# Will this change to a Trainium2 kernel pass its check?

The kernel runs 3 model parts in a row (glmedge, zamba, falcon3) on the 8 cores of one Trainium2 chip. It is written with Tile and Bass and kept as a source tree under src/, which a build step joins into one file. The check builds it, runs it in the instruction-level simulator with the race detector on, and compares the outputs with a reference. The source before the change passes.

## The change

~~~diff
--- a/src/common/partial.py
+++ b/src/common/partial.py
@@ -1,8 +1,8 @@
 from src.common import exchange, matmul
-def groups(k, n, b, banks, weights, features, sems):
+def groups(k, n, b, span, banks, weights, features, sems):
     pe, act, dve = sems
     message = k.t.m_part[:, n % 2]
-    for q in range(4):
+    for q in span:
         i = 4 * b + q
         ps, before = k.bank[banks[i % len(banks)]], i - len(banks)
         if before >= 0:
--- a/src/falcon3/tokens.py
+++ b/src/falcon3/tokens.py
@@ -1,7 +1,7 @@
 from src.common import vectors
 from src.common.types import AF, F32, I32, OP
 def emit(k):
-    t, s, ps = k.t, k.s, k.bank[1]
+    t, s, ps = k.t, k.s, k.bank[5][:, 448:480]
     tok = t.x3[:, :, 0:64].rearrange("p m (i two) -> p m i two", two=2)[:, :, :, 1]
     gain = t.vec[:, vectors.FA:vectors.FA + 2].unsqueeze(2).to_broadcast([128, 2, 32])
     halves = lambda a: a.rearrange("p m (h i) -> p h m i", h=2)
@@ -12,9 +12,9 @@
     k.act.wait_ge(s.x3_dve, 2)
     k.act.activation(t.fsq[:], tok, AF.Square).then_inc(s.fx_act, 1)
     k.pe.wait_ge(s.fx_act, 1)
-    k.pe.wait_ge(s.kt_act, 8)
+    k.pe.wait_ge(s.x3_dve, 2)
     for m in range(2):
-        last = k.pe.matmul(ps[:, 0:32], t.ones[:], t.fsq[:, m, :], start=m == 0, stop=m == 1)
+        last = k.pe.matmul(ps, t.ones[:], t.fsq[:, m, :], start=m == 0, stop=m == 1)
     last.then_inc(s.fx_pe, 1)
     k.dve.wait_ge(s.fx_dve, 1)
     k.act.wait_ge(s.fx_pe, 1)
@@ -22,7 +22,7 @@
     for d in range(4):
         to = t.m_x3[:, 2 * d:2 * d + 2, :]
         k.dve.tensor_copy(to[:, :, 0:32].rearrange("p h (m i) -> p h m i", m=2), halves(t.sx[:])).then_inc(s.fx_dve, 1)
-        k.act.copy(to[:, :, 32:64].bitcast(F32), ps[:, 0:32].rearrange("p (h i) -> p h i", h=2)).then_inc(s.fx_act, 1)
+        k.act.copy(to[:, :, 32:64].bitcast(F32), ps.rearrange("p (h i) -> p h i", h=2)).then_inc(s.fx_act, 1)
         k.pool.tensor_copy(to[:, :, 64:96].rearrange("p h (m i) -> p h m i", m=2), halves(tok)).then_inc(s.fx_pool, 1)
     k.pool.wait_ge(s.fx_dve, 5)
     k.pool.wait_ge(s.fx_act, 5)
--- a/src/glmedge/down.py
+++ b/src/glmedge/down.py
@@ -1,18 +1,19 @@
 from src.common import exchange, norm, outputs, partial, stream, vectors
 from src.common.types import AF, OP
 from src.glmedge import plan
-def project(k, b):
+def project(k, b, span):
     t, s = k.t, k.s
-    if b == 0:
+    if (b, span[0]) == (0, 0):
         for i in range(3):
             k.pe.wait_ge(s.full[plan.WD[i]], plan.FULL_WD[i])
         k.pe.wait_ge(s.ffn_dve, 21)
     weights = lambda j: stream.view(k, plan.WD[j // 2], 2, 2048)[:, j % 2, :]
     features = [t.hid[:, j, b * 128:(b + 1) * 128] for j in range(6)]
-    partial.groups(k, b, b, (0, 1, 2, 3), weights, features, (s.down_pe, s.down_act, s.down_dve))
-    k.pool.wait_ge(s.down_act, 2 * b + 2)
-    k.pool.wait_ge(s.down_dve, 2 * b + 2)
-    exchange.send(k, exchange.PART, b, t.m_part[:, b % 2, :, 0:256], s.part_sent[b % 2])
+    partial.groups(k, b, b, span, (0, 1, 2, 3), weights, features, (s.down_pe, s.down_act, s.down_dve))
+    if span[-1] == 3:
+        k.pool.wait_ge(s.down_act, 2 * b + 2)
+        k.pool.wait_ge(s.down_dve, 2 * b + 2)
+        exchange.send(k, exchange.PART, b, t.m_part[:, b % 2, :, 0:256], s.part_sent[b % 2])
 def add(k, b):
     t, s, cols, ps = k.t, k.s, slice(b * 128, (b + 1) * 128), k.bank[6 + b % 2]
     k.pe.wait_ge(s.recv[exchange.PART][b], 16)
@@ -39,7 +40,8 @@
     k.pool.wait_ge(s.x2_dve, 3 * b + 3)
     exchange.send(k, exchange.X2, b, k.t.m_x2[:, b, :], s.sent)
 def store(k, b):
-    k.pe.wait_ge(k.s.bc_act, 7 + b)
+    k.pe.wait_ge(k.s.bc_act, (7, 7, 9)[b])
+    k.pe.wait_ge(k.s.out_act, b)
     k.pe.wait_ge(k.s.x2_dve, 3 * b + 1)
     outputs.turn(k, 0, b, k.t.x2, k.bank[5][:])
     outputs.send(k, 0, b)
--- a/src/schedule.py
+++ b/src/schedule.py
@@ -9,6 +9,7 @@
 from src.zamba import loads as zloads
 from src.zamba import oproj as zoproj
 from src.zamba import prep as zprep
+FRONT, REAR = (0, 1), (2, 3)
 def start(k):
     vectors.gain(k)
     for b in range(3):
@@ -16,7 +17,7 @@
     vectors.angles(k)
     stream.emit(k, loads.first(k))
     vectors.load(k)
-    stream.emit(k, loads.rest(k) + zloads.loads(k) + floads.loads(k) + zloads.last(k) + floads.last(k))
+    stream.emit(k, loads.rest(k) + zloads.early(k) + zloads.gate(k) + floads.loads(k) + floads.last(k))
     k.act.preload_act_table_set(norm.TABLE)
     consts.emit(k)
     prep.gain(k)
@@ -75,32 +76,36 @@
         ffn.project(k, j)
         ffn.activate(k, j)
     zprep.emit(k)
-    for b in range(3):
-        down.project(k, b)
-        if b > 0:
-            down.add(k, b - 1)
-            if b > 1:
-                down.hand_over(k, 0)
+    down.project(k, 0, FRONT + REAR)
+    down.project(k, 1, FRONT + REAR)
+    down.add(k, 0)
+    down.project(k, 2, FRONT)
+    down.hand_over(k, 0)
+    down.project(k, 2, REAR)
+    down.add(k, 1)
 def zamba_front(k):
     project.statistics(k, 0)
-    project.project(k, 0)
+    project.project(k, 0, 0)
+    down.hand_over(k, 1)
+    project.project(k, 0, 1)
     dt.project(k, 0)
     down.add(k, 2)
     down.tell(k)
     project.spread(k, 0)
     project.scale(k, 0)
-    down.hand_over(k, 1)
-    down.store(k, 0)
     project.statistics(k, 1)
+    project.project(k, 1, 0)
     down.hand_over(k, 2)
-    project.project(k, 1)
+    for b in range(2):
+        down.store(k, b)
+    project.project(k, 1, 1)
     dt.project(k, 1)
     project.spread(k, 1)
     project.scale(k, 1)
-    down.store(k, 1)
     zprep.factors(k)
     project.statistics(k, 2)
-    project.project(k, 2)
+    project.project(k, 2, 0)
+    project.project(k, 2, 1)
     dt.project(k, 2)
     dt.softplus(k)
     project.spread(k, 2)
@@ -112,72 +117,73 @@
     dt.turn(k)
     for i in range(4, 6):
         conv.convolve(k, i)
-    project.gate(k, 0, 0)
-    project.gate(k, 0, 1)
     link.products(k)
-def zamba_back(k):
+    for part in range(2):
+        project.gate(k, 0, part)
     for r in range(3):
         link.values(k, r)
+def zamba_back(k):
+    turn = lambda *which: [keys.turn(k, i) for i in which]
     for g in range(2):
         scan.fade(k, 0, g, 0)
-        keys.turn(k, g)
     project.gate_silu(k, 0)
     project.gate(k, 1, 0)
     scan.mix(k, 0, 0)
     scan.mix(k, 0, 1)
     gate.emit(k, 0)
-    for b in range(3):
-        outputs.arrived(k, 0, b)
     scan.fade(k, 1, 0, 0)
     scan.fade(k, 1, 0, 1)
-    keys.turn(k, 2)
+    turn(0, 1)
+    zoproj.project(k, 0, FRONT)
+    gate.sums(k, 0)
+    zoproj.project(k, 0, REAR)
+    for b in range(3):
+        outputs.arrived(k, 0, b)
+    scan.fade(k, 1, 1, 0)
+    turn(2)
+    scan.fade(k, 1, 1, 1)
+    turn(3)
     project.gate(k, 1, 1)
-    scan.fade(k, 1, 1, 0)
-    keys.turn(k, 3)
-    gate.sums(k, 0)
-    zoproj.project(k, 0)
-    scan.fade(k, 1, 1, 1)
     project.gate_silu(k, 1)
-    project.gate(k, 2, 0)
     scan.mix(k, 1, 0)
     scan.mix(k, 1, 1)
     gate.emit(k, 1)
-    keys.turn(k, 4)
-    keys.turn(k, 5)
+    for part in range(2):
+        project.gate(k, 2, part)
+    project.gate_silu(k, 2)
+    zoproj.add(k, 0)
+    turn(4, 5)
+    tokens.emit(k)
     for r in range(3):
         scan.fade(k, 2, 0, r)
-        keys.turn(k, 6 + r)
-    project.gate(k, 2, 1)
+        turn(6 + r)
+    zoproj.project(k, 1, FRONT)
     gate.sums(k, 1)
-    zoproj.project(k, 1)
-    project.gate_silu(k, 2)
-    for b in range(9, 13):
-        keys.turn(k, b)
-    zoproj.add(k, 0)
+    zoproj.project(k, 1, REAR)
+    zoproj.store(k, 0)
+    turn(9, 10, 11, 12)
     scan.mix(k, 2, 0)
-    for b in range(13, 16):
-        keys.turn(k, b)
-    tokens.emit(k)
-    zoproj.store(k, 0)
+    turn(13, 14, 15)
+    fqkv.statistics(k)
+    fqkv.project(k)
+    fqkv.rotate(k)
     for r in range(3):
         scan.fade(k, 2, 1, r)
     scan.mix(k, 2, 1)
     gate.emit(k, 2)
-    fqkv.statistics(k)
-    fqkv.project(k)
-    fqkv.rotate(k)
-    gate.sums(k, 2)
-    zoproj.project(k, 2)
     attend.scores(k)
     attend.softmax(k)
     zoproj.add(k, 1)
+    zoproj.project(k, 2, FRONT)
+    gate.sums(k, 2)
+    attend.turn(k)
+    zoproj.project(k, 2, REAR)
+    attend.mix(k)
+    foproj.project(k)
     zoproj.store(k, 1)
-    attend.turn(k)
-    attend.mix(k)
-    zoproj.add(k, 2)
-    foproj.project(k)
     for b in range(2):
         outputs.arrived(k, 1, b)
+    zoproj.add(k, 2)
     zoproj.store(k, 2)
     final.emit(k)
 def run(tc, ins, outs):
--- a/src/zamba/gate.py
+++ b/src/zamba/gate.py
@@ -30,6 +30,10 @@
     if b == 0:
         k.pe.wait_ge(s.bc_act, 9)
         k.pe.wait_ge(s.out_act, 3)
+    else:
+        k.pe.wait_ge(s.bc_act, 9 + b)
+        k.pe.wait_ge(s.x3_dve, 2 * b - 1)
+        k.pe.wait_ge(s.fx_act, 5)
     norm.partial(k, k.t.gq[:], ps)
     k.dve.wait_ge(s.ss_pe, 7 + b)
     k.dve.wait_ge(s.part_sent[(3 + b) % 2], 16 * ((3 + b) // 2))
--- a/src/zamba/loads.py
+++ b/src/zamba/loads.py
@@ -1,22 +1,23 @@
 import concourse.bass as bass
 from src.common import exchange, stream
 from src.zamba import plan
-def loads(k):
+def _halves(k, slots, of, free):
+    out = []
+    for i, slot in enumerate(slots):
+        to = stream.view(k, slot, 8, 512)
+        out.append((slot, free[i], [(to[:, a:a + 4, :], of[:, 8 * i + a:8 * i + a + 4, :]) for a in (0, 4)]))
+    return out
+def early(k):
     s = k.s
     u, pair = k.ins["zamba_w_u"].rearrange("(k p) c -> p k c", p=128), k.pid // 2
     to = stream.view(k, plan.PG, 16, 128)
     out = [(plan.PG, (s.oproj_pe, 3), [(to[:, :, 64 * i:64 * i + 64], u[:, :, bass.ds(pair * 64 + c, 64)]) for i, c in enumerate((4096, 4352))])]
-    wide = ((plan.V, u[:, :, bass.ds(k.pid * 512, 512)], ((s.qkv_pe, 3), (s.ffn_pe, 3))),
-            (plan.Z, k.ins["zamba_w_z"].rearrange("(k p) c -> p k c", p=128), ((s.recv[exchange.X2][2], 16), None)))
-    for slots, of, free in wide:
-        for i, slot in enumerate(slots):
-            to = stream.view(k, slot, 8, 512)
-            out.append((slot, free[i], [(to[:, a:a + 4, :], of[:, 8 * i + a:8 * i + a + 4, :]) for a in (0, 4)]))
-    return out
-def last(k):
-    of, out = k.ins["zamba_w_o"].rearrange("(j p) c -> p j c", p=128), []
+    out += _halves(k, plan.V, u[:, :, bass.ds(k.pid * 512, 512)], ((s.qkv_pe, 3), (s.ffn_pe, 3)))
+    of = k.ins["zamba_w_o"].rearrange("(j p) c -> p j c", p=128)
     for i, slot in enumerate(plan.O):
         to = stream.view(k, slot, 2, 2048)
-        out.append((slot, None, [(to[:, j], of[:, 2 * i + j]) for j in range(2)]))
+        out.append((slot, (s.ffn_pe, (7, 11)[i]), [(to[:, j], of[:, 2 * i + j]) for j in range(2)]))
     return out
+def gate(k):
+    return _halves(k, plan.Z, k.ins["zamba_w_z"].rearrange("(k p) c -> p k c", p=128), ((k.s.recv[exchange.X2][2], 16), None))
 
--- a/src/zamba/oproj.py
+++ b/src/zamba/oproj.py
@@ -1,15 +1,17 @@
 from src.common import exchange, norm, outputs, partial, stream
 from src.common.types import OP
 from src.zamba import plan
-def project(k, b):
+def project(k, b, span):
     t, s = k.t, k.s
-    if b == 0:
+    if (b, span[0]) == (0, 0):
         for slot in plan.O:
             k.pe.wait_ge(s.full[slot], plan.FULL)
         k.pe.wait_ge(s.lk_act, 3)
     k.pe.wait_ge(s.gt_dve, 4 * b + 4)
     weights = lambda j: stream.view(k, plan.O[j // 2], 2, 2048)[:, j % 2, :]
-    partial.groups(k, 3 + b, b, (6, 7), weights, [t.mg[:, b % 2, j, :] for j in range(4)], (s.zo_pe, s.zo_act, s.zo_dve))
+    partial.groups(k, 3 + b, b, span, (6, 7), weights, [t.mg[:, b % 2, j, :] for j in range(4)], (s.zo_pe, s.zo_act, s.zo_dve))
+    if span[-1] < 3:
+        return
     if b == 0:
         k.pool.wait_ge(s.credit[1], 16)
     k.pool.wait_ge(s.zo_act, 2 * b + 2)
@@ -22,7 +24,7 @@
     k.act.preload_act_table_set(norm.TABLE)
     norm.gathered(k, 9 + b, exchange.sums(k, exchange.ZPART, b), 4096, t.eps5)
     k.pe.wait_ge(s.recv[exchange.ZPART][b], 16)
-    k.pe.wait_ge(s.ss_dve, min(8 + b, 9))
+    k.pe.wait_ge(s.ss_dve, 7 + b)
     k.pe.wait_ge(s.out_act, 3 + b)
     partial.add(k, exchange.ZPART, b, ps[:, 0:256]).then_inc(s.za_pe, 1)
     norm.spread(k, 9 + b, 5, 27 + 3 * b, first=256)
@@ -33,6 +35,7 @@
     k.dve.tensor_tensor(out=t.x3[:, :, cols], in0=t.zy[:], in1=t.x2[:, :, cols], op=OP.add).then_inc(s.x3_dve, 1)
 def store(k, b):
     k.pe.wait_ge(k.s.x3_dve, 2 * b + 2)
+    k.pe.wait_ge(k.s.ss_dve, min(8 + b, 9))
     outputs.turn(k, 1, b, k.t.x3, k.bank[5][:])
     outputs.send(k, 1, b)
 
--- a/src/zamba/project.py
+++ b/src/zamba/project.py
@@ -5,27 +5,29 @@
     return stream.view(k, slots[c // 8], 8, 512)[:, c % 8, cols]
 def _x(k, c, b):
     return exchange.place(k, exchange.X2, b)[:, c // 2, c % 2 * 128:c % 2 * 128 + 128]
-def project(k, b):
+def project(k, b, part):
     s = k.s
-    if b == 0:
-        for slot in (plan.PG, *plan.V):
-            k.pe.wait_ge(s.full[slot], plan.FULL)
-        k.pe.wait_ge(s.down_act, 6)
-        k.pe.wait_ge(s.down_dve, 6)
-    elif b == 2:
-        k.pe.wait_ge(s.zu_dve, 2)
-    k.pe.wait_ge(s.recv[exchange.X2][b], 16)
-    for j in range(4):
+    if part == 0:
+        if b == 0:
+            for slot in (plan.PG, *plan.V):
+                k.pe.wait_ge(s.full[slot], plan.FULL)
+            k.pe.wait_ge(s.down_act, 6)
+            k.pe.wait_ge(s.down_dve, 6)
+        elif b == 2:
+            k.pe.wait_ge(s.zu_dve, 2)
+        k.pe.wait_ge(s.recv[exchange.X2][b], 16)
+    for j in (2 * part, 2 * part + 1):
         matmul.run(k, k.bank[b % 2][:, j * 128:(j + 1) * 128], [(_weights(k, plan.V, c, slice(j * 128, j * 128 + 128)), _x(k, c, b)) for c in range(16)])
-    w = stream.view(k, plan.PG, 16, 128)
-    matmul.run(k, k.bank[2 + b % 2][:, 0:128], [(w[:, c, :], _x(k, c, b)) for c in range(16)]).then_inc(s.zp_pe, 1)
+    if part:
+        w = stream.view(k, plan.PG, 16, 128)
+        matmul.run(k, k.bank[2 + b % 2][:, 0:128], [(w[:, c, :], _x(k, c, b)) for c in range(16)]).then_inc(s.zp_pe, 1)
 def statistics(k, b):
     k.act.wait_ge(k.s.recv[exchange.X2][b], 16)
     k.act.preload_act_table_set(norm.TABLE)
     norm.gathered(k, 6 + b, exchange.sums(k, exchange.X2, b), 2048, k.t.eps5)
 def spread(k, b):
     if b > 0:
-        k.pe.wait_ge(k.s.out_act, b)
+        k.pe.wait_ge(k.s.out_act, 2)
     norm.spread(k, 6 + b, 5, 18 + 3 * b)
 def scale(k, b):
     t, s, cols = k.t, k.s, slice(4 + b * 128, 132 + b * 128)
~~~

## Review

The new token sums take columns 448 to 479 of bank 5. What does src/common/norm.py wait on and increment for the spreads and the gate sums?

~~~text
$ cat -n src/common/norm.py | sed -n '1,60p'
1	from src.common.types import AF, F32
2	TABLE = "natural_log_exp_and_others"
3	PLAN = [
4	    ("ss", "state", 13824, [128, 12], F32), ("rs", "state", 13888, [128, 12], F32), ("eight", "state", 13952, [128, 8], F32),
5	    ("bc", "state", 9216, [128, 6, 128], F32),
6	]
7	def gathered(k, n, parts, width, eps):
8	    k.act.wait_ge(k.s.norm_act, 3 * n - 3)
9	    k.act.activation(k.t.eight[:], parts, AF.Copy, accum_out=k.t.ss[:, n:n + 1]).then_inc(k.s.norm_act, 1)
10	    root(k, slice(n, n + 1), width, eps, 3 * n - 2)
11	def root(k, cols, width, eps, before):
12	    t, s = k.t, k.s
13	    k.act.wait_ge(s.norm_act, before)
14	    k.act.activation(t.rs[:, cols], t.ss[:, cols], AF.Ln, bias=eps[:], scale=1.0 / width).then_inc(s.norm_act, 1)
15	    k.act.wait_ge(s.norm_act, before + 1)
16	    k.act.activation(t.rs[:, cols], t.rs[:, cols], AF.Exp, scale=-0.5).then_inc(s.norm_act, 1)
17	def spread(k, n, bank, ready, count=1, first=0):
18	    t, s, ps = k.t, k.s, k.bank[bank][:, first:first + 128 * count]
19	    k.pe.wait_ge(s.norm_act, ready)
20	    k.pe.wait_ge(s.bc_act, n)
21	    for i in range(count):
22	        last = k.pe.matmul(ps[:, i * 128:(i + 1) * 128], t.rs[:, n + i:n + i + 1].to_broadcast([128, 128]), t.identf[:], start=True, stop=True)
23	    last.then_inc(s.norm_pe, count)
24	    k.act.wait_ge(s.norm_pe, n + count)
25	    k.act.copy(t.bc[:, n % 6:n % 6 + count, :], ps.rearrange("p (i t) -> p i t", i=count)).then_inc(s.bc_act, count)
26	def partial(k, squares, out, last=True):
27	    blocks = squares.shape[1]
28	    for m in range(blocks):
29	        ins = k.pe.matmul(out, squares[:, m, :], k.t.ones[:, 0:1], start=m == 0, stop=m == blocks - 1)
30	    if last:
31	        ins.then_inc(k.s.ss_pe, 1)
32	def attach(k, count, ps, message):
33	    k.dve.wait_ge(k.s.ss_pe, count)
34	    k.dve.tensor_copy(message.bitcast(F32), ps).then_inc(k.s.ss_dve, 1)
~~~

The slot numbers decide which weight loads share memory. Which slots does the plan of src/glmedge name, and which lines there call stream.view or wait on full?

~~~text
$ grep -rnE 'plan\.[A-Z]+|^ *[A-Z][A-Z_]*(, [A-Z_]+)* *= *[\(\[0-9]|full\[' src/glmedge
src/glmedge/down.py:8:            k.pe.wait_ge(s.full[plan.WD[i]], plan.FULL_WD[i])
src/glmedge/down.py:10:    weights = lambda j: stream.view(k, plan.WD[j // 2], 2, 2048)[:, j % 2, :]
src/glmedge/plan.py:2:SCALE = 0.088388348
src/glmedge/plan.py:3:PLAN = [
src/glmedge/plan.py:15:WKV, WQ, WO, WGU, WD = 0, 1, 2, 3, (9, 10, 0)
src/glmedge/plan.py:16:FULL_WD = (32, 32, 64)
src/glmedge/attention.py:23:        k.dve.tensor_scalar(out=t.stat[:, 1, u:u + 1], in0=t.stat[:, 0, u:u + 1], scalar1=-plan.SCALE, scalar2=None, op0=OP.mult).then_inc(s.att_max, 1)
src/glmedge/attention.py:25:        k.act.activation(t.p[:, u, :n], k.bank[6 + h][:, :n], AF.Exp, bias=t.stat[:, 1, u:u + 1], scale=plan.SCALE, accum_out=t.stat[:, 2, u:u + 1]).then_inc(s.att_act, 1)
src/glmedge/ffn.py:4:BLOCK_BANKS = (4, 6, 7)
src/glmedge/ffn.py:18:        k.pe.wait_ge(s.full[plan.WGU], 32)
src/glmedge/ffn.py:19:        k.pe.wait_ge(s.full[plan.WGU + 1], 32)
src/glmedge/ffn.py:23:        w = stream.view(k, plan.WGU + up, 16, 256)
src/glmedge/ffn.py:38:            k.pe.wait_ge(s.full[plan.WGU + j + up], 32)
src/glmedge/ffn.py:39:        w, ps = stream.view(k, plan.WGU + j // 2 * 2 + up, 16, 256)[:, :, j % 2 * 128:j % 2 * 128 + 128], k.bank[BANKS[j][up]]
src/glmedge/loads.py:9:    to = stream.view(k, plan.WKV, 2, 16, 128)
src/glmedge/loads.py:10:    kv = (plan.WKV, None, [(to[:, i], _w(k, n).rearrange("(p k) c -> p k c", k=16)) for i, n in enumerate(("w_k", "w_v"))])
src/glmedge/loads.py:11:    to, of = stream.view(k, plan.WQ, 16, 256), _w(k, "w_q").rearrange("(p k) c -> p k c", k=16)
src/glmedge/loads.py:12:    return [kv, (plan.WQ, None, [(to[:, a:a + 8, :], of[:, a:a + 8, :]) for a in (0, 8)])]
src/glmedge/loads.py:15:    out = [_rows(k, plan.WO, "w_o", slice(0, 256))]
src/glmedge/loads.py:18:        out += [_rows(k, plan.WGU + 2 * i, "w_gate", cols, after if i == 1 else None), _rows(k, plan.WGU + 2 * i + 1, "w_up", cols)]
src/glmedge/loads.py:21:        to = stream.view(k, plan.WD[i], 2, 2048)
src/glmedge/loads.py:22:        out.append((plan.WD[i], (k.s.qkv_pe, 3), [(to[:, j], of[:, 2 * i + j]) for j in range(2)]))
src/glmedge/qkv.py:6:    kv, q = stream.view(k, plan.WKV, 2, 16, 128), stream.view(k, plan.WQ, 16, 256)
src/glmedge/qkv.py:10:            k.pe.wait_ge(s.full[plan.WKV], 32)
src/glmedge/qkv.py:11:            k.pe.wait_ge(s.full[plan.WQ], 32)
src/glmedge/oproj.py:9:    s, w = k.s, stream.view(k, plan.WO, 16, 256)
src/glmedge/oproj.py:11:        k.pe.wait_ge(s.full[plan.WO], 32)
~~~

Slots WGU start at 3, and WD uses 9, 10 and 0. Which slots does the Zamba plan use, and where do its tiles lie?

~~~text
$ grep -rnE . src/zamba/plan.py
1:from src.common.types import BF16, F32
2:PLAN = [
3:    ("diag", "scratch", 0, [128, 5, 4, 128], BF16), ("zs", "scratch", 0, [128, 512], F32), ("sz", "scratch", 2048, [128, 2, 512], BF16),
4:    ("skipv", "scratch", 4096, [128, 512], BF16),
5:    ("u", "scratch", 5120, [128, 5, 388], BF16), ("pz", "scratch", 5120, [128, 4, 512], BF16),
6:    ("uT", "scratch", 9216, [128, 4, 384], BF16), ("pg", "scratch", 12288, [64, 2, 384], BF16), ("link", "scratch", 13824, [128, 3, 384], BF16),
7:    ("vd", "scratch", 16128, [128, 3, 512], BF16), ("ez", "scratch", 19200, [128, 2, 512], BF16),
8:    ("ga", "state", 0, [128, 512], BF16), ("gg", "state", 1024, [128, 512], BF16), ("gq", "state", 2048, [128, 4, 128], BF16),
9:    ("zy", "state", 3072, [128, 2, 128], F32), ("nrun", "state", 4096, [128, 384], BF16), ("th", "state", 4864, [128, 512], BF16),
10:    ("dx", "state", 5888, [128, 3, 8], F32), ("dl", "state", 5984, [128, 3, 8], F32), ("dt", "state", 6080, [128, 3, 8], F32),
11:    ("dh", "state", 6176, [128, 3, 8], F32), ("da", "state", 6272, [128, 3, 8], F32), ("dr", "state", 6368, [128, 3, 8], F32),
12:    ("split", "state", 6464, [128, 2, 3, 24], BF16), ("ea", "state", 6752, [128, 8], F32), ("skip", "state", 6784, [128, 4], BF16),
13:    ("go", "state", 6816, [128, 4], BF16), ("run", "state", 6848, [128, 384], BF16),
14:    ("mg", "message", 0, [128, 2, 4, 128], BF16),
15:    ("x3", "message", 12928, [128, 2, 384], BF16),
16:]
17:PG, V, Z, O = 2, (1, 3), (4, 5), (6, 7)
18:FULL = 64
~~~

Which count frees each slot that the Falcon weight loads fill?

~~~text
$ grep -rnE . src/falcon3/loads.py
1:from src.common import stream
2:from src.falcon3 import plan
3:def _cache(k, slots, name, free):
4:    out = []
5:    for i, slot in enumerate(slots):
6:        of = k.ins["falcon3_" + name][8 * i:8 * i + 8].rearrange("b o (s two) e -> s (b o) (two e)", two=2)
7:        to = stream.view(k, slot, 8, 512)
8:        out.append((slot, free[i], [(to[:, a:a + 4, :], of[:, a:a + 4, :]) for a in (0, 4)]))
9:    return out
10:def loads(k):
11:    s, w = k.s, lambda name: k.ins["falcon3_" + name].rearrange("(k p) c -> p k c", p=128)
12:    read, used = (s.down_pe, 12), (s.zp_pe, 3)
13:    out = _cache(k, plan.K, "k_past", ((s.ffn_pe, 11), read))
14:    for i, slot in enumerate(plan.Q):
15:        to = stream.view(k, slot, 8, 512)
16:        out.append((slot, read, [(to[:, a:a + 4, :], w("w_q")[:, 8 * i + a:8 * i + a + 4, :]) for a in (0, 4)]))
17:    for slot, name in ((plan.WK, "w_k"), (plan.WV, "w_v")):
18:        to = stream.view(k, slot, 16, 256)
19:        out.append((slot, used, [(to[:, a:a + 8, :], w(name)[:, a:a + 8, :]) for a in (0, 8)]))
20:    return out + _cache(k, plan.V, "v_past", (used, used))
21:def last(k):
22:    out, w = [], k.ins["falcon3_w_o"].rearrange("(k p) c -> p k c", p=128)
23:    for i, slot in enumerate(plan.O):
24:        to = stream.view(k, slot, 2, 2048)
25:        out.append((slot, (k.s.kt_pe, 8 * i + 8), [(to[:, a], w[:, 2 * i + a, :]) for a in (0, 1)]))
26:    return out
~~~

The new loads of plan.O wait on ffn_pe 7 and 11. In what order does src/glmedge/ffn.py raise ffn_pe, and which weight slots has it read by then?

~~~text
$ cat -n src/glmedge/ffn.py | sed -n '1,70p'
1	from src.common import exchange, matmul, norm, stream
2	from src.common.types import AF, OP
3	from src.glmedge import plan
4	BLOCK_BANKS = (4, 6, 7)
5	BANKS = {2: (0, 1), 3: (2, 3), 4: (4, 6), 5: (0, 1)}
6	def _x(k, c, b):
7	    return exchange.place(k, exchange.X1, b)[:, c // 2, c % 2 * 128:c % 2 * 128 + 128]
8	def statistics(k, b):
9	    k.act.wait_ge(k.s.recv[exchange.X1][b], 16)
10	    k.act.preload_act_table_set(norm.TABLE)
11	    norm.gathered(k, 3 + b, exchange.sums(k, exchange.X1, b), 2048, k.t.eps6)
12	def spread(k, b):
13	    k.pe.wait_ge(k.s.own_act, 2)
14	    norm.spread(k, 3 + b, 5, 3 * b + 9)
15	def project_block(k, b):
16	    s = k.s
17	    if b == 0:
18	        k.pe.wait_ge(s.full[plan.WGU], 32)
19	        k.pe.wait_ge(s.full[plan.WGU + 1], 32)
20	        k.pe.wait_ge(s.att_act, 6)
21	    k.pe.wait_ge(s.recv[exchange.X1][b], 16)
22	    for up in range(2):
23	        w = stream.view(k, plan.WGU + up, 16, 256)
24	        for j in range(2):
25	            pairs = [(w[:, c, j * 128:(j + 1) * 128], _x(k, c, b)) for c in range(16)]
26	            last = matmul.run(k, k.bank[BLOCK_BANKS[b]][:, (2 * up + j) * 128:(2 * up + j + 1) * 128], pairs)
27	    last.then_inc(s.ffn_pe, 1)
28	def project(k, j):
29	    s = k.s
30	    if j == 2:
31	        k.pe.wait_ge(s.att_mix, 3)
32	    elif j == 3:
33	        k.pe.wait_ge(s.ss_dve, 3)
34	    else:
35	        k.pe.wait_ge(s.ffn_dve, {4: 5, 5: 11}[j])
36	    for up in range(2):
37	        if j % 2 == 0:
38	            k.pe.wait_ge(s.full[plan.WGU + j + up], 32)
39	        w, ps = stream.view(k, plan.WGU + j // 2 * 2 + up, 16, 256)[:, :, j % 2 * 128:j % 2 * 128 + 128], k.bank[BANKS[j][up]]
40	        for b in range(3):
41	            last = matmul.run(k, ps[:, b * 128:(b + 1) * 128], [(w[:, c, :], _x(k, c, b)) for c in range(16)])
42	        last.then_inc(s.ffn_pe, 1)
43	def _finish(k, step, silu, gs, us, out):
44	    k.act.wait_ge(k.s.ffn_dve, 3 * step + 1)
45	    k.act.activation(silu, gs, AF.Silu).then_inc(k.s.ffn_act, 1)
46	    k.dve.wait_ge(k.s.ffn_act, step + 1)
47	    k.dve.wait_ge(k.s.ffn_dve, 3 * step + 2)
48	    k.dve.tensor_tensor(out=out, in0=silu, in1=us, op=OP.mult).then_inc(k.s.ffn_dve, 1)
49	def activate_block(k, b):
50	    t, s, i, ps = k.t, k.s, b % 2, k.bank[BLOCK_BANKS[b]]
51	    pair = lambda a: a.rearrange("p (j t) -> p j t", j=2)
52	    bc = t.bc[:, 3 + b, :].unsqueeze(1).to_broadcast([128, 2, 128])
53	    k.dve.wait_ge(s.bc_act, 4 + b)
54	    k.dve.wait_ge(s.ffn_pe, b + 1)
55	    for up, to in ((0, t.gs), (1, t.us)):
56	        k.dve.tensor_tensor(out=pair(to[:, i, 0:256]), in0=pair(ps[:, up * 256:up * 256 + 256]), in1=bc, op=OP.mult).then_inc(s.ffn_dve, 1)
57	    _finish(k, b, pair(t.silu[:, i, 0:256]), pair(t.gs[:, i, 0:256]), pair(t.us[:, i, 0:256]), t.hid[:, 0:2, b * 128:(b + 1) * 128])
58	def activate(k, j):
59	    t, s, i, step = k.t, k.s, (j + 1) % 2, j + 1
60	    rows = t.bc[:, 3:6, :].rearrange("p b t -> p (b t)")
61	    for up, to in ((0, t.gs), (1, t.us)):
62	        k.dve.wait_ge(s.ffn_pe, 2 * j + up)
63	        k.dve.tensor_tensor(out=to[:, i], in0=k.bank[BANKS[j][up]][:, 0:384], in1=rows, op=OP.mult).then_inc(s.ffn_dve, 1)
64	    _finish(k, step, t.silu[:, i], t.gs[:, i], t.us[:, i], t.hid[:, j, :])
~~~

Slots 6 and 7 are last read by FFN at ffn_pe 7 and 10. The gate sums get new waits on bc_act, x3_dve and fx_act. What does src/zamba/gate.py do before and after them?

~~~text
$ cat -n src/zamba/gate.py | sed -n '1,50p'
1	from src.common import norm
2	from src.common.types import AF, F32, OP
3	def emit(k, b):
4	    t, s, cols = k.t, k.s, slice(b * 128, (b + 1) * 128)
5	    four = lambda a: a.rearrange("p (j t) -> p j t", j=4)
6	    wide = lambda a: a.unsqueeze(2).to_broadcast([128, 4, 128])
7	    k.dve.wait_ge(s.zc_dve, 26)
8	    k.dve.wait_ge(s.cv_pe, 6)
9	    k.dve.wait_ge(s.gt_dve, 4 * b)
10	    k.dve.tensor_tensor(out=four(t.skipv[:]), in0=t.uT[:, :, cols], in1=wide(t.skip[:]), op=OP.mult).then_inc(s.gt_dve, 1)
11	    k.dve.wait_ge(s.mx_pe, 2 * b + 2)
12	    k.dve.wait_ge(s.gt_dve, 4 * b + 1)
13	    k.dve.tensor_tensor(out=t.ga[:], in0=k.bank[4][:], in1=t.skipv[:], op=OP.add).then_inc(s.gt_dve, 1)
14	    k.dve.wait_ge(s.gt_dve, 4 * b + 2)
15	    k.dve.wait_ge(s.z_dve, 2 * b + 2)
16	    k.dve.wait_ge(s.gt_act, b)
17	    k.dve.tensor_tensor(out=t.gg[:], in0=t.ga[:], in1=t.sz[:, b % 2, :], op=OP.mult).then_inc(s.gt_dve, 1)
18	    k.dve.wait_ge(s.gt_dve, 4 * b + 3)
19	    if b == 0:
20	        k.dve.wait_ge(s.sent, 16 * 9)
21	    elif b == 2:
22	        k.dve.wait_ge(s.zo_pe, 4)
23	    k.dve.tensor_tensor(out=t.mg[:, b % 2], in0=four(t.gg[:]), in1=wide(t.go[:]), op=OP.mult).then_inc(s.gt_dve, 1)
24	    k.act.wait_ge(s.gt_dve, 4 * b + 3)
25	    k.act.wait_ge(s.ss_pe, 6 + b)
26	    k.act.activation(t.gq[:].rearrange("p j t -> p (j t)"), t.gg[:], AF.Square, scale=0.5).then_inc(s.gt_act, 1)
27	def sums(k, b):
28	    s, ps = k.s, k.bank[5][:, 384 + b:385 + b]
29	    k.pe.wait_ge(s.gt_act, b + 1)
30	    if b == 0:
31	        k.pe.wait_ge(s.bc_act, 9)
32	        k.pe.wait_ge(s.out_act, 3)
33	    norm.partial(k, k.t.gq[:], ps)
34	    k.dve.wait_ge(s.ss_pe, 7 + b)
35	    k.dve.wait_ge(s.part_sent[(3 + b) % 2], 16 * ((3 + b) // 2))
36	    k.dve.tensor_copy(k.t.m_part[:, (3 + b) % 2, :, 256:258].bitcast(F32), ps.unsqueeze(1).to_broadcast([128, 8, 1])).then_inc(s.ss_dve, 1)
~~~

Bank 5 carries the gate sums at columns 384 to 386. The add and store of the Zamba output share bank 5 with the new token sums. What are the waits in src/zamba/oproj.py?

~~~text
$ cat -n src/zamba/oproj.py | sed -n '1,50p'
1	from src.common import exchange, norm, outputs, partial, stream
2	from src.common.types import OP
3	from src.zamba import plan
4	def project(k, b):
5	    t, s = k.t, k.s
6	    if b == 0:
7	        for slot in plan.O:
8	            k.pe.wait_ge(s.full[slot], plan.FULL)
9	        k.pe.wait_ge(s.lk_act, 3)
10	    k.pe.wait_ge(s.gt_dve, 4 * b + 4)
11	    weights = lambda j: stream.view(k, plan.O[j // 2], 2, 2048)[:, j % 2, :]
12	    partial.groups(k, 3 + b, b, (6, 7), weights, [t.mg[:, b % 2, j, :] for j in range(4)], (s.zo_pe, s.zo_act, s.zo_dve))
13	    if b == 0:
14	        k.pool.wait_ge(s.credit[1], 16)
15	    k.pool.wait_ge(s.zo_act, 2 * b + 2)
16	    k.pool.wait_ge(s.zo_dve, 2 * b + 2)
17	    k.pool.wait_ge(s.ss_dve, 7 + b)
18	    exchange.send(k, exchange.ZPART, b, t.m_part[:, (3 + b) % 2], s.part_sent[(3 + b) % 2])
19	def add(k, b):
20	    t, s, cols, ps = k.t, k.s, slice(b * 128, (b + 1) * 128), k.bank[5]
21	    k.act.wait_ge(s.recv[exchange.ZPART][b], 16)
22	    k.act.preload_act_table_set(norm.TABLE)
23	    norm.gathered(k, 9 + b, exchange.sums(k, exchange.ZPART, b), 4096, t.eps5)
24	    k.pe.wait_ge(s.recv[exchange.ZPART][b], 16)
25	    k.pe.wait_ge(s.ss_dve, min(8 + b, 9))
26	    k.pe.wait_ge(s.out_act, 3 + b)
27	    partial.add(k, exchange.ZPART, b, ps[:, 0:256]).then_inc(s.za_pe, 1)
28	    norm.spread(k, 9 + b, 5, 27 + 3 * b, first=256)
29	    k.dve.wait_ge(s.bc_act, 10 + b)
30	    k.dve.wait_ge(s.x3_dve, 2 * b)
31	    k.dve.tensor_tensor(out=t.zy[:], in0=ps[:, 0:256].rearrange("p (m t) -> p m t", m=2), in1=t.bc[:, 3 + b, :].unsqueeze(1).to_broadcast([128, 2, 128]), op=OP.mult).then_inc(s.x3_dve, 1)
32	    k.dve.wait_ge(s.x3_dve, 2 * b + 1)
33	    k.dve.tensor_tensor(out=t.x3[:, :, cols], in0=t.zy[:], in1=t.x2[:, :, cols], op=OP.add).then_inc(s.x3_dve, 1)
34	def store(k, b):
35	    k.pe.wait_ge(k.s.x3_dve, 2 * b + 2)
36	    outputs.turn(k, 1, b, k.t.x3, k.bank[5][:])
37	    outputs.send(k, 1, b)
~~~

The token step loses its wait on kt_act and moves ahead of several fades and key turns. What does src/falcon3/tokens.py read and write?

~~~text
$ cat -n src/falcon3/tokens.py | sed -n '1,50p'
1	from src.common import vectors
2	from src.common.types import AF, F32, I32, OP
3	def emit(k):
4	    t, s, ps = k.t, k.s, k.bank[1]
5	    tok = t.x3[:, :, 0:64].rearrange("p m (i two) -> p m i two", two=2)[:, :, :, 1]
6	    gain = t.vec[:, vectors.FA:vectors.FA + 2].unsqueeze(2).to_broadcast([128, 2, 32])
7	    halves = lambda a: a.rearrange("p m (h i) -> p h m i", h=2)
8	    k.dve.wait_ge(s.z_pe, 3)
9	    k.dve.wait_ge(s.x3_dve, 2)
10	    k.dve.tensor_tensor(out=t.sx[:], in0=tok, in1=gain, op=OP.mult).then_inc(s.fx_dve, 1)
11	    k.act.wait_ge(s.z_pe, 3)
12	    k.act.wait_ge(s.x3_dve, 2)
13	    k.act.activation(t.fsq[:], tok, AF.Square).then_inc(s.fx_act, 1)
14	    k.pe.wait_ge(s.fx_act, 1)
15	    k.pe.wait_ge(s.kt_act, 8)
16	    for m in range(2):
17	        last = k.pe.matmul(ps[:, 0:32], t.ones[:], t.fsq[:, m, :], start=m == 0, stop=m == 1)
18	    last.then_inc(s.fx_pe, 1)
19	    k.dve.wait_ge(s.fx_dve, 1)
20	    k.act.wait_ge(s.fx_pe, 1)
21	    k.pool.wait_ge(s.x3_dve, 2)
22	    for d in range(4):
23	        to = t.m_x3[:, 2 * d:2 * d + 2, :]
24	        k.dve.tensor_copy(to[:, :, 0:32].rearrange("p h (m i) -> p h m i", m=2), halves(t.sx[:])).then_inc(s.fx_dve, 1)
25	        k.act.copy(to[:, :, 32:64].bitcast(F32), ps[:, 0:32].rearrange("p (h i) -> p h i", h=2)).then_inc(s.fx_act, 1)
26	        k.pool.tensor_copy(to[:, :, 64:96].rearrange("p h (m i) -> p h m i", m=2), halves(tok)).then_inc(s.fx_pool, 1)
27	    k.pool.wait_ge(s.fx_dve, 5)
28	    k.pool.wait_ge(s.fx_act, 5)
29	    k.pool.wait_ge(s.fx_pool, 4)
30	    k.pool.remote_dma_broadcast_einops(t.xr[:].bitcast(I32), t.m_x3[:].bitcast(I32), remote_sem=s.x3_here, local_sem=s.sent, rearrange="R p S f -> S p R f")
~~~

The key turns move relative to tokens and scan. Which bank, count and tile does src/falcon3/keys.py use?

~~~text
$ cat -n src/falcon3/keys.py | sed -n '1,50p'
1	from src.common import stream
2	from src.common.types import BF16
3	from src.falcon3 import plan
4	def turn(k, b):
5	    t, s, i = k.t, k.s, b // 8
6	    half = k.bank[1][:].bitcast(BF16)
7	    if b == 0:
8	        k.pe.wait_ge(s.vd_dve, 1)
9	    if b % 8 == 0:
10	        k.pe.wait_ge(s.full[plan.K[i]], plan.FULL_K[i])
11	    if b > 0:
12	        k.pe.wait_ge((s.kt_act, s.kt_dve)[b % 2], (b + 1) // 2)
13	    cache = stream.view(k, plan.K[i], 8, 2, 256)[:, b % 8]
14	    for c in range(2):
15	        for h in range(2):
16	            last = k.pe.transpose(half[:, (2 * c + h) * 128:(2 * c + h + 1) * 128], cache[:, h, c * 128:(c + 1) * 128], t.ident[:])
17	    last.then_inc(s.kt_pe, 1)
18	    out, of = t.kT[:, b, :, 0:256], half[:, 0:512].rearrange("p (c s) -> p c s", c=2)
19	    if b % 2 == 0:
20	        k.dve.wait_ge(s.kt_pe, b + 1)
21	        k.dve.tensor_copy(out, of).then_inc(s.kt_dve, 1)
22	    else:
23	        k.act.wait_ge(s.kt_pe, b + 1)
24	        k.act.copy(out, of).then_inc(s.kt_act, 1)
~~~

The Falcon projections now stand before the last fades, adds and sums. Which banks, tiles and waits do the steps of src/falcon3/qkv.py use?

~~~text
$ cat -n src/falcon3/qkv.py | sed -n '1,78p'
1	from src.common import matmul, norm, stream, vectors
2	from src.common.types import AF, AX, F32, OP
3	from src.falcon3 import plan
4	BLOCKS = (("q", 0), ("q", 256), ("k", 0), ("q", 128), ("q", 384), ("k", 128), ("v", 0), ("v", 128))
5	def statistics(k):
6	    t, s = k.t, k.s
7	    k.dve.wait_ge(s.x3_here, 16)
8	    k.dve.tensor_reduce(out=t.fss[:], in_=t.xr[:, :, 32:64].bitcast(F32).rearrange("p r i -> p i r"), axis=AX.X, op=OP.add).then_inc(s.fx_dve, 1)
9	    k.act.wait_ge(s.fx_dve, 6)
10	    k.act.preload_act_table_set(norm.TABLE)
11	    k.act.activation(t.frs[:], t.fss[:], AF.Ln, bias=t.eps6[:], scale=1.0 / 2048).then_inc(s.fx_act, 1)
12	    k.act.wait_ge(s.fx_act, 6)
13	    k.act.activation(t.frs[:], t.frs[:], AF.Exp, scale=-0.5).then_inc(s.fx_act, 1)
14	def _weights(k, name, c0, c):
15	    if name == "q":
16	        return stream.view(k, plan.Q[c // 8], 8, 512)[:, c % 8, c0:c0 + 128]
17	    return stream.view(k, plan.WK if name == "k" else plan.WV, 16, 256)[:, c, c0:c0 + 128]
18	def project(k):
19	    t, s = k.t, k.s
20	    k.pe.wait_ge(s.x3_here, 16)
21	    k.pe.wait_ge(s.fx_act, 5)
22	    for i in range(2):
23	        k.pe.wait_ge(s.full[plan.Q[i]], plan.FULL_Q[i])
24	    k.pe.wait_ge(s.full[plan.WK], plan.FULL_WK)
25	    k.pe.wait_ge(s.full[plan.WV], plan.FULL_WV)
26	    for i, (name, c0) in enumerate(BLOCKS):
27	        pairs = [(_weights(k, name, c0, c), t.xr[:, c // 2, c % 2 * 16:c % 2 * 16 + 16]) for c in range(16)]
28	        last = matmul.run(k, k.bank[1][:, 16 * i:16 * i + 16], pairs)
29	    last.then_inc(s.fx_pe, 1)
30	def rotate(k):
31	    t, s = k.t, k.s
32	    cos, sin = (t.vec[:, c:c + 1] for c in (vectors.COS, vectors.SIN))
33	    step = lambda i: i.then_inc(s.fx_dve, 1)
34	    k.dve.wait_ge(s.fx_pe, 2)
35	    k.dve.wait_ge(s.fx_act, 7)
36	    step(k.dve.tensor_tensor(out=t.fa[:], in0=k.bank[1][:, 0:128].rearrange("p (n i) -> p n i", n=8), in1=t.frs[:].unsqueeze(1).to_broadcast([128, 8, 16]), op=OP.mult))
37	    k.dve.wait_ge(s.fx_dve, 7)
38	    lo, hi = t.fa[:, 0:3, :], t.fa[:, 3:6, :]
39	    step(k.dve.tensor_scalar(out=t.ft[:, 0], in0=hi, scalar1=sin, scalar2=None, op0=OP.mult))
40	    step(k.dve.tensor_scalar(out=t.ft[:, 1], in0=lo, scalar1=sin, scalar2=None, op0=OP.mult))
41	    k.dve.wait_ge(s.fx_dve, 9)
42	    k.dve.wait_ge(s.kt_act, 8)
43	    for c, (x, op) in enumerate(((lo, OP.subtract), (hi, OP.add))):
44	        q = t.qm[:, c, :].rearrange("p (b s) -> p s b", s=34)[:, 0:2, :]
45	        step(k.dve.scalar_tensor_tensor(out=q, in0=x[:, 0:2, :], scalar=cos, in1=t.ft[:, c, 0:2, :], op0=OP.mult, op1=op))
46	        step(k.dve.scalar_tensor_tensor(out=t.kT[:, :, c, 256], in0=x[:, 2, :], scalar=cos, in1=t.ft[:, c, 2, :], op0=OP.mult, op1=op))
~~~

The Falcon projection writes bank 1, columns 0 to 127, after waits on x3_here, fx_act 5 and loads only, while turn 15 has its bank 1 copied by act. Which lines of all src wait on or raise kt_act, kt_dve or kt_pe?

~~~text
$ grep -rnE 'kt_act|kt_dve|kt_pe' src
src/common/sems.py:13:    kt_pe kt_dve kt_act fx_dve fx_act fx_pool fx_pe x3_here fin_here
src/falcon3/tokens.py:15:    k.pe.wait_ge(s.kt_act, 8)
src/falcon3/loads.py:25:        out.append((slot, (k.s.kt_pe, 8 * i + 8), [(to[:, a], w[:, 2 * i + a, :]) for a in (0, 1)]))
src/falcon3/attend.py:7:    k.pe.wait_ge(s.kt_dve, 8)
src/falcon3/qkv.py:42:    k.dve.wait_ge(s.kt_act, 8)
src/falcon3/keys.py:12:        k.pe.wait_ge((s.kt_act, s.kt_dve)[b % 2], (b + 1) // 2)
src/falcon3/keys.py:17:    last.then_inc(s.kt_pe, 1)
src/falcon3/keys.py:20:        k.dve.wait_ge(s.kt_pe, b + 1)
src/falcon3/keys.py:21:        k.dve.tensor_copy(out, of).then_inc(s.kt_dve, 1)
src/falcon3/keys.py:23:        k.act.wait_ge(s.kt_pe, b + 1)
src/falcon3/keys.py:24:        k.act.copy(out, of).then_inc(s.kt_act, 1)
~~~

Does src/common/matmul.py add any wait before the first write of a run?

~~~text
$ grep -rnE . src/common/matmul.py
1:def run(k, out, pairs, first=True, last=True):
2:    pairs = list(pairs)
3:    for i, (lhsT, rhs) in enumerate(pairs):
4:        ins = k.pe.matmul(out, lhsT, rhs, start=first and i == 0, stop=last and i == len(pairs) - 1)
5:    return ins
~~~

The grep over all of src shows the removed line 15 of src/falcon3/tokens.py was the sole PE wait on kt_act 8; matmul.run adds no wait. Does the check report the overwrite of bank 1 by fqkv.project as a data race?

## Verdict

1. The change moves the token sums to bank 5 and ahead of key turns 6 to 15, and drops the PE wait on kt_act 8.
2. Loads: slots 6 and 7 are last read at ffn_pe 7 and 10; the new waits are 7 and 11. Closed.
3. Bank 5: for b 1 and 2 gate.sums waits for bc_act 9 + b, x3_dve 2b - 1 and fx_act 5, for b 0 for bc_act 9 and out_act 3; the later add waits for ss_dve 7 + b and out_act 3 + b; store waits for ss_dve. Closed.
4. Bank 1: turn 15 transposes into it, and act copies half[:, 0:512] (float columns 0 to 255), raising kt_act to 8. Before, PE waited for that in tokens.emit, which preceded fqkv.project.
5. Now fqkv.project follows turn 15 directly on PE. Its waits are x3_here 16, fx_act 5 (reached by the token copies, before turn 15) and full counts of loads that do not wait for kt_act. Turn 15 itself waits for kt_dve 8, which covers turn 14. PE then overwrites columns 0 to 127 of bank 1. The DVE wait on kt_act 8 in rotate comes after these writes, and matmul.run has no wait. Nothing orders act's read with PE's write: a data race.

Forecast: data race.

## The check

~~~text
tile_stack_glmedge_zamba_falcon3.py: 40 modules, 1516 lines
E   concourse.bass_interp.WorkerRaceCondition: Worker process crashed during simulation: 7 (exit code 1), 8 (exit code 1)
E   Worker 7 raised bass_rust.PsumBankConflict: PSUM bank conflict (core 6): PE WRITE(bank1) and the earlier Activation READ(bank1) both use PSUM bank 1, partitions 0-31, and nothing orders them: the earlier instruction is Activation instruction #129 and engine PE is only synchronized with Activation instructions through #128. Two engines may not access one 2048-byte PSUM bank within the same 32-partition quadrant at the same time, reads included and whether or not their bytes overlap (here partitions 0-127 on Activation and 0-127 on PE): the bank is one single-ported RAM per partition and the hardware does not arbitrate. On trn2 the NEFF runs to completion and NRT reports TRAINIUM_NC_ERROR_TYPE_PSUM_COLLISION (NRT_EXEC_COMPLETED_WITH_ERR, code 1004), a colliding read can return corrupted data and a colliding Activation or DVE write is mostly dropped; measured for every pairing of a PE write, an Activation read or write and a DVE read or write in one block, clean across quadrants and across banks. Order the two with a semaphore wait, or put them on different banks. (neuron-cc's sched
E   Prior Instruction I-3643 : ACT TensorCopy wait:S[kt_pe]>=16 out=[dt.bfloat16@timed_kernel/kT_190_set+7740:[[8256, 128], [258, 2], [1, 256]]] in=[dt.bfloat16@bank1_set:[[1024, 128], [1, 512]]]  update:S[kt_act]++1 layer=timed_kernel
E   Current Instruction I-3657 :  PE Matmult wait:S[full1]>=96 out=[dt.float32@bank1_set:[[512, 128], [1, 16]]] in=[dt.bfloat16@timed_kernel/xr_194_set:[[768, 128], [1, 16]], dt.bfloat16@timed_kernel/weights_133_set+40960:[[45056, 128], [1, 128]]] start_tensor_calc=True stop_tensor_calc=False tile_size=(128, 128) tile_position=(0, 0)  layer=timed_kernel
E   Prior READ AP: PhysicalAccessPattern(ap=[[1024, 128], [1, 512]], offset=0, dtype=dt.bfloat16, dynamic_ap_info=None, memref='bank1', memsetref='bank1_set', shape_register=None, bass_ap=None)
E   Current WRITE AP: PhysicalAccessPattern(ap=[[512, 128], [1, 16]], offset=0, dtype=dt.float32, dynamic_ap_info=None, memref='bank1', memsetref='bank1_set', shape_register=None, bass_ap=None)
E   Prior Instruction Traceback:
E     File "test_sim_stack_glmedge_zamba_falcon3.py", line 1161, in test_tile_stack_glmedge_zamba_falcon3
E       _rtest()
E     File "test_sim_stack_glmedge_zamba_falcon3.py", line 867, in test_tile_stack_glmedge_zamba_falcon3
E       _ret = tile_stack_glmedge_zamba_falcon3_kernel(tc, ins, outs)
E     File "src/main.py:16, in tile_stack_glmedge_zamba_falcon3_kernel
E       schedule__run(tc, ins, outs)
E     File "src/schedule.py:197, in schedule__run
E       schedule__zamba_back(k)
E     File "src/schedule.py:166, in schedule__zamba_back
E       turn(13, 14, 15)
E     File "src/schedule.py:126, in <lambda>
E       turn = lambda *which: [falcon3_keys__turn(k, i) for i in which]
E     File "src/falcon3/keys.py:24, in falcon3_keys__turn
E       k.act.copy(out, of).then_inc(s.kt_act, 1)
E   Current Instruction Traceback:
E     File "test_sim_stack_glmedge_zamba_falcon3.py", line 1161, in test_tile_stack_glmedge_zamba_falcon3
E       _rtest()
E     File "test_sim_stack_glmedge_zamba_falcon3.py", line 867, in test_tile_stack_glmedge_zamba_falcon3
E       _ret = tile_stack_glmedge_zamba_falcon3_kernel(tc, ins, outs)
E     File "src/main.py:16, in tile_stack_glmedge_zamba_falcon3_kernel
E       schedule__run(tc, ins, outs)
E     File "src/schedule.py:197, in schedule__run
E       schedule__zamba_back(k)
E     File "src/schedule.py:168, in schedule__zamba_back
E       falcon3_qkv__project(k)
E     File "src/falcon3/qkv.py:28, in falcon3_qkv__project
E       last = common_matmul__run(k, k.bank[1][:, 16 * i:16 * i + 16], pairs)
E     File "src/common/matmul.py:4, in common_matmul__run
E       ins = k.pe.matmul(out, lhsT, rhs, start=first and i == 0, stop=last and i == len(pairs) - 1)
E   (The other workers' errors are in this exception's `raised`, and on stderr.)
1 failed
~~~

## Finding the cause

The check confirmed the race on bank 1 between the act copy of turn 15 and the first matmul of fqkv.project. With the missing order put back at the start of fqkv.project, does the changed kernel pass on all cores?

The message names a PE write and the earlier Activation read of bank 1. The read is the copy at src/falcon3/keys.py line 24 for turn 15, which waits for kt_pe 16 and raises kt_act to 8; the write is the first matmul of fqkv.project, src/falcon3/qkv.py line 28. In turn 15 PE waits for kt_dve 8 and not for its own copy. Before the change, tokens.emit stood between the two and made PE wait for kt_act 8. The change moved tokens.emit ahead of turn 6 and replaced that wait with x3_dve 2. The waits left in fqkv.project, x3_here 16, fx_act 5 and the load counts, do not cover the copy, and the DVE wait in rotate comes too late.

~~~diff
--- a/src/falcon3/qkv.py
+++ b/src/falcon3/qkv.py
@@ -19,6 +19,7 @@
     t, s = k.t, k.s
     k.pe.wait_ge(s.x3_here, 16)
     k.pe.wait_ge(s.fx_act, 5)
+    k.pe.wait_ge(s.kt_act, 8)
     for i in range(2):
         k.pe.wait_ge(s.full[plan.Q[i]], plan.FULL_Q[i])
     k.pe.wait_ge(s.full[plan.WK], plan.FULL_WK)
~~~

The kernel likely passes. PE now waits for the copy of turn 15 before it writes bank 1, and the eight increments of kt_act all stand earlier in program order. The tokens keep their early place on bank 5.

~~~text
tile_stack_glmedge_zamba_falcon3.py: 40 modules, 1517 lines
Relative error of output 0 in the simulator: 4.443e-03
Relative error of output 1 in the simulator: 6.683e-03
Relative error of output 2 in the simulator: 7.691e-03
1 passed
~~~

## Why

In src/falcon3/keys.py, turn 15 transposes into bank 1, and act copies it out, raising kt_act to 8; PE itself waits there for kt_dve 8, which covers turn 14. The change moved tokens.emit from after turn 15 to between turns 5 and 6 and dropped its PE wait on kt_act 8. Nothing then ordered that copy before the first matmul of fqkv.project, which writes bank 1. The run named exactly these two instructions in a WorkerRaceCondition with a PSUM bank conflict. With a PE wait on kt_act 8 added to src/falcon3/qkv.py and nothing else altered, the kernel passed.

In the source before the change and in the version that passed, PE waited for kt_act 8 between turn 15 and its next write to bank 1; in the version that failed, that wait was missing.

Read before the verdict: src/common/norm.py:1-60, src/glmedge/ffn.py:1-70, src/zamba/gate.py:1-50, src/zamba/oproj.py:1-50, src/falcon3/tokens.py:1-50, src/falcon3/keys.py:1-50, src/falcon3/qkv.py:1-78.
